# Will this change to a Trainium2 kernel pass its check?

The kernel runs 3 model parts in a row (switch, bloom560, glmedge) on the 8 cores of one Trainium2 chip. It is written with Tile and Bass and kept as a source tree under src/, which a build step joins into one file. The check builds it, runs it in the instruction-level simulator with the race detector on, and compares the outputs with a reference. The source before the change passes.

## The change

~~~diff
--- a/src/bloom560/attention.py
+++ b/src/bloom560/attention.py
@@ -17,7 +17,7 @@
         if u % 4 == 0:
             self.wait_for(u // 4, Q, K)
         if u in (8, 9):
-            self.wait_for(3, Q if u == 8 else TURNED)
+            self.wait_for(3, K if u == 8 else TURNED)
         super().score(u)
     def turn(self, u, *only):
         if u == 1:
@@ -47,7 +47,7 @@
     k.dve.wait(k.nc.scalar, biases)
     k.dve.wait(k.nc.vector, biases)
     last = {}
-    zero, one, two, three = (Projection(k, c, banks, last) for c, banks in enumerate(((3, 1, 5, 7), (3, 1, 1, 3), (3, 1, 1, 1), (1, 3, 3, 3))))
+    zero, one, two, three = (Projection(k, c, banks, last) for c, banks in enumerate(((3, 1, 5, 7), (3, 1, 1, 3), (3, 1, 3, 3), (3, 1, 3, 3))))
     for m in (K, Q):
         zero.project(m)
         zero.take(m)
@@ -57,15 +57,15 @@
         (1, "score"): lambda: (one.take(K), one.project(Q)),
         (1, "mix"): zero.turn,
         (2, "score"): lambda: (one.take(Q), one.project(V)),
-        (3, "score"): lambda: (one.take(V), two.project(K)),
+        (3, "score"): lambda: one.take(V),
         (3, "turn"): one.turn,
-        (4, "score"): lambda: (two.take(K), two.project(Q)),
-        (5, "score"): lambda: (two.take(Q), two.project(V)),
-        (6, "score"): lambda: (two.take(V), three.project(K)),
-        (6, "turn"): two.turn,
+        (4, "score"): lambda: two.project(K),
+        (5, "score"): lambda: (two.take(K), two.project(Q)),
+        (6, "score"): lambda: (two.take(Q), two.project(V)),
+        (6, "mix"): lambda: (two.take(V), three.project(K)),
         (7, "score"): lambda: (three.take(K), three.project(Q)),
-        (7, "turn"): lambda: (three.take(Q), three.project(V)),
-        (7, "mix"): lambda: three.take(V),
-        (8, "score"): three.turn,
+        (7, "turn"): two.turn,
+        (8, "score"): lambda: (three.take(Q), three.project(V)),
+        (8, "mix"): lambda: (three.take(V), three.turn()),
     })
 
~~~

## Review

The change alters the bank tuples of Projections two and three, the hooks after units 3 to 8, and the wait before unit 8 in src/bloom560/attention.py. What do lines 1 to 80 of that file set for waits, banks and order?

~~~text
$ cat -n src/bloom560/attention.py | sed -n '1,80p'
1	from src.bloom560.qkv import K, Q, TURNED, V, Projection
2	from src.common.softmax import Units
3	class Attention(Units):
4	    order = [(h, 2 * c + i) for c in range(3) for h in range(2) for i in range(2)] + [(1, 7), (0, 7), (1, 6), (0, 6)]
5	    units = [(h, i, 128 * i + 128) for h, i in order]
6	    on_dve = (1, 3, 5, 7, 9, 11, 13)
7	    def __init__(self, k, projections):
8	        super().__init__(k)
9	        a, self.projections = k.a, projections
10	        self.key, self.v = a.k2, a.v2
11	        self.s, self.p, self.pt, self.nat, self.negm, self.rec, self.back = a.s2, a.p2, a.pt2, a.nat2, a.negm2, a.rec2, a.ident
12	    def wait_for(self, c, *what):
13	        for m in what:
14	            for counter, tick in self.projections[c].ticks[m]:
15	                counter.wait(self.k.nc.tensor, tick)
16	    def score(self, u):
17	        if u % 4 == 0:
18	            self.wait_for(u // 4, Q, K)
19	        if u in (8, 9):
20	            self.wait_for(3, Q if u == 8 else TURNED)
21	        super().score(u)
22	    def turn(self, u, *only):
23	        if u == 1:
24	            self.wait_for(0, V)
25	        super().turn(u, *only)
26	    def mix(self, u):
27	        if u % 4 == 0:
28	            self.wait_for(u // 4, TURNED)
29	        super().mix(u)
30	    def place(self, u):
31	        return 2 * self.units[u][0] + self.units[u][1] % 2
32	    def q(self, head, tile):
33	        return (self.k.a.qb2 if head else self.k.a.qa2)[:, 128 * tile : 128 * tile + 128]
34	    def bias(self, head, tile, n):
35	        return self.k.a.alibi2[:, head, 1024 - n : 1024]
36	    def weights(self, p, j):
37	        return p[:, 128 * j : 128 * j + 128]
38	    def sent(self, g, i, n, turned, on_act):
39	        pairs = []
40	        for h in range(2):
41	            lo, hi = max(i, 2 * h), min(i + n, 2 * h + 2)
42	            if lo < hi:
43	                out = self.k.a.mix2[64 * h : 64 * h + 64, 4 * (lo % 2) : 4 * (lo % 2 + hi - lo), 32 * g : 32 * g + 32]
44	                pairs.append((out, turned[:, 128 * (lo - i) : 128 * (hi - i)].rearrange("p (s j) -> p s j", j=32)))
45	        return pairs
46	def attention(k, biases):
47	    k.dve.wait(k.nc.scalar, biases)
48	    k.dve.wait(k.nc.vector, biases)
49	    last = {}
50	    zero, one, two, three = (Projection(k, c, banks, last) for c, banks in enumerate(((3, 1, 5, 7), (3, 1, 1, 3), (3, 1, 1, 1), (1, 3, 3, 3))))
51	    for m in (K, Q):
52	        zero.project(m)
53	        zero.take(m)
54	    zero.project(V)
55	    Attention(k, (zero, one, two, three)).run({
56	        (0, "score"): lambda: (zero.take(V), one.project(K)),
57	        (1, "score"): lambda: (one.take(K), one.project(Q)),
58	        (1, "mix"): zero.turn,
59	        (2, "score"): lambda: (one.take(Q), one.project(V)),
60	        (3, "score"): lambda: (one.take(V), two.project(K)),
61	        (3, "turn"): one.turn,
62	        (4, "score"): lambda: (two.take(K), two.project(Q)),
63	        (5, "score"): lambda: (two.take(Q), two.project(V)),
64	        (6, "score"): lambda: (two.take(V), three.project(K)),
65	        (6, "turn"): two.turn,
66	        (7, "score"): lambda: (three.take(K), three.project(Q)),
67	        (7, "turn"): lambda: (three.take(Q), three.project(V)),
68	        (7, "mix"): lambda: three.take(V),
69	        (8, "score"): three.turn,
70	    })
~~~

Lines 1 to 70 show that unit 8 waits on TensorE for the Q ticks of Projection three and unit 9 for its TURNED ticks, and that Projection takes a four-entry bank tuple. How does src/bloom560/qkv.py use the banks, the ticks and the shared dictionary last?

~~~text
$ cat -n src/bloom560/qkv.py | sed -n '1,80p'
1	from src.bloom560.config import KIN
2	from src.common.arena import BF
3	from src.common.kernel import ACTF, ALU
4	Q, K, V, TURNED = range(4)
5	N = 256
6	class Projection:
7	    def __init__(self, k, c, banks, last):
8	        self.k, self.c, self.banks, self.ticks, self.last = k, c, banks, {}, last
9	        self.cols, self.z = slice(N * c, N * c + N), getattr(k.a, f"zall2_{c}")[:].rearrange("p r k j -> p k r j")
10	    def bank(self, m):
11	        for counter, tick in self.last.get(self.banks[m], ()):
12	            counter.wait(self.k.nc.tensor, tick)
13	        return self.k.a.bank(self.banks[m])
14	    def project(self, m):
15	        a, nc = self.k.a, self.k.nc
16	        out = self.bank(m)[:, 0:N].rearrange("p (r j) -> p r j", r=8)
17	        for t in range(KIN):
18	            last = nc.tensor.matmul(out, a.wqkv2[:, t, m, :], self.z[:, t, :, :], start=t == 0, stop=t == KIN - 1)
19	        self.projected = self.k.pe(last)
20	    def take(self, m):
21	        k, a, v, s = self.k, self.k.a, self.k.nc.vector, self.k.nc.scalar
22	        bank, head_a, head_b = a.bank(self.banks[m])[:, 0:N], slice(0, 64), slice(64, 128)
23	        k.pe.wait(s if m == V else v, self.projected)
24	        if m == V:
25	            ticks = [(k.act, k.act(s.activation(a.vt2[:, self.cols], bank, ACTF.Identity, bias=a.bias2[:, 2:3])))]
26	        elif m == K:
27	            ticks = [(k.dve, k.dve(v.tensor_scalar(a.k2[:, self.cols], bank, a.bias2[:, 1:2], None, op0=ALU.add)))]
28	        else:
29	            k.pe.wait(s, self.projected)
30	            one = k.act(s.activation(a.qa2[head_a, self.cols], bank[head_a, :], ACTF.Identity, bias=a.bias2[head_a, 3:4], scale=0.125))
31	            two = k.dve(v.tensor_scalar(a.qb2[head_b, self.cols], bank[head_b, :], a.bias2[head_b, 0:1], 0.125, op0=ALU.add, op1=ALU.mult))
32	            ticks = [(k.act, one), (k.dve, two)]
33	        self.ticks[m] = self.last[self.banks[m]] = ticks
34	    def turn(self):
35	        k, a, c, nc = self.k, self.k.a, self.c, self.k.nc
36	        for counter, tick in self.ticks[V]:
37	            counter.wait(nc.tensor, tick)
38	        self.bank(TURNED)
39	        vt = a.bank(self.banks[TURNED], dtype=BF)[:, 0:N]
40	        for i in range(2):
41	            last = nc.tensor.transpose(vt[:, 128 * i : 128 * i + 128], a.vt2[:, N * c + 128 * i : N * c + 128 * i + 128], a.ident[:])
42	        k.pe.wait(nc.scalar, k.pe(last))
43	        out = a.v2[:, 2 * c : 2 * c + 2, :, 0:64]
44	        self.ticks[TURNED] = self.last[self.banks[TURNED]] = [(k.act, k.act(nc.scalar.copy(out, vt.rearrange("p (i h e) -> p i h e", i=2, h=2))))]
~~~

The bank tuples of attention.py line 50 go to Projection; the hooks of lines 55 to 70 are passed to run, which Attention takes from Units, imported from src/common/softmax.py. In what order does Units call score, turn, mix and the hooks, and which PSUM banks does each unit write?

~~~text
$ cat -n src/common/softmax.py | sed -n '1,80p'
1	from src.common.arena import BF
2	from src.common.kernel import ACTF, ALU
3	from src.common.warm import warm
4	COLUMNS = (slice(0, 65), slice(65, 130))
5	def spread(half, i, n, turned):
6	    if n == 4:
7	        return [(half.rearrange("p s (b j) -> p b s j", b=2), turned.rearrange("p (b s j) -> p b s j", b=2, s=8))]
8	    pairs, at = [], 0
9	    while n:
10	        m, b, s = 2 - i % 2 if n > 1 else 1, i // 2, 4 * (i % 2)
11	        pairs.append((half[:, s : s + 4 * m, 32 * b : 32 * b + 32], turned[:, at : at + 128 * m].rearrange("p (s j) -> p s j", j=32)))
12	        i, n, at = i + m, n - m, at + 128 * m
13	    return pairs
14	class Units:
15	    key = v = s = p = pt = nat = negm = rec = back = None
16	    units = on_dve = ()
17	    def __init__(self, k):
18	        self.k, self.t, self.last = k, {}, len(self.units) - 1
19	    def wait(self, engine, *key):
20	        counter, tick = self.t[key]
21	        counter.wait(engine, tick)
22	    def place(self, u):
23	        return self.units[u][1] % 4
24	    def mixed(self, u):
25	        return (6 + u // 4 % 2 if u < self.last else 7 - u // 4 % 2), self.place(u)
26	    def halves(self, u):
27	        n = self.units[u][2] // 128
28	        mid = (n + 1) // 2 if u == self.last else n
29	        return [(i, lo, hi, bank) for i, lo, hi, bank in ((0, 0, mid, 4 + u % 2), (1, mid, n, 0)) if lo < hi]
30	    def score(self, u):
31	        k, nc, (head, tile, n) = self.k, self.k.nc, self.units[u]
32	        if u >= 2:
33	            self.wait(nc.tensor, "max", u - 2)
34	        out = k.a.bank(2 * (u % 2), 2)
35	        for x in range(0, n, 512):
36	            last = nc.tensor.matmul(out[:, x : min(n, x + 512)], self.q(head, tile), self.key[:, x : min(n, x + 512)], start=True, stop=True)
37	        self.t["score", u] = k.pe, k.pe(last)
38	    def maximum(self, u):
39	        k, v, (head, tile, n) = self.k, self.k.nc.vector, self.units[u]
40	        self.wait(v, "score", u)
41	        if u >= 2:
42	            self.wait(v, "exp", u - 2, 0)
43	        self.t["max", u] = k.dve, k.dve(v.tensor_tensor_reduce(
44	            out=self.s[:, u % 2, 0:n], in0=k.a.bank(2 * (u % 2), 2)[:, 0:n], in1=self.bias(head, tile, n), scale=-1.0, scalar=3.0e38,
45	            op0=ALU.add, op1=ALU.min, accum_out=self.negm[:, u : u + 1],
46	        ))
47	    def exp(self, u):
48	        k, s = self.k, self.k.nc.scalar
49	        self.wait(s, "max", u)
50	        if u >= 2:
51	            self.wait(s, "turn", u - 2, 0)
52	        for i, lo, hi, _ in self.halves(u):
53	            x = slice(128 * lo, 128 * hi)
54	            self.t["exp", u, i] = k.act, k.act(s.activation(self.p[:, u % 2, x], self.s[:, u % 2, x], ACTF.Exp, bias=self.negm[:, u : u + 1], scale=-1.0))
55	    def turn(self, u, only=slice(None)):
56	        k, nc = self.k, self.k.nc
57	        for i, lo, hi, bank in self.halves(u)[only]:
58	            self.wait(nc.tensor, "exp", u, i)
59	            if u >= 2:
60	                self.wait(nc.tensor, *(("max", u - 1) if i else ("copy", u - 2, 0)))
61	            for j in range(lo, hi):
62	                last = nc.tensor.transpose(k.a.bank(bank, dtype=BF)[:, 128 * (j - lo) : 128 * (j - lo) + 128], self.weights(self.p[:, u % 2, :], j), k.a.ident[:])
63	            self.t["turn", u, i] = k.pe, k.pe(last)
64	    def copy(self, u):
65	        k, nc = self.k, self.k.nc
66	        on_dve = u in self.on_dve or u == self.last
67	        eng, c, copy = (nc.vector, k.dve, nc.vector.tensor_copy) if on_dve else (nc.scalar, k.act, nc.scalar.copy)
68	        for i, lo, hi, bank in self.halves(u):
69	            self.wait(eng, "turn", u, i)
70	            if u >= 2 and not i:
71	                self.wait(eng, "mix", u - 2)
72	            self.t["copy", u, i] = c, c(copy(self.pt[:, u % 2, 128 * lo : 128 * hi], k.a.bank(bank, dtype=BF)[:, 0 : 128 * (hi - lo)]))
73	    def mix(self, u):
74	        k, nc, (bank, place), taken = self.k, self.k.nc, self.mixed(u), COLUMNS[self.units[u][0]]
75	        if u % 4 == 0 and u >= 8:
76	            self.wait(nc.tensor, "sent", u - 8)
77	        if u == self.last:
78	            self.wait(nc.tensor, "sent", u - 7)
79	        out, v, n = k.a.bank(bank)[:, 128 * place : 128 * place + 65], self.v[:].rearrange("p j h e -> p j (h e)"), self.units[u][2] // 128
80	        for i, lo, hi, _ in self.halves(u):
~~~

Score of unit u writes bank 2*(u%2) and, where n exceeds 512 (from unit 8 on), its neighbour; qkv.py banks wait only on the dictionary last, turns use banks 4 and 5 and, for the second half of the last unit, bank 0; mixes use banks 6 and 7. In softmax.py from line 80, how does run interleave the stages and when is a hook called?

~~~text
$ cat -n src/common/softmax.py | sed -n '80,159p'
80	        for i, lo, hi, _ in self.halves(u):
81	            self.wait(nc.tensor, "copy", u, i)
82	            for j in range(lo, hi):
83	                last = nc.tensor.matmul(out, self.pt[:, u % 2, 128 * j : 128 * j + 128], v[:, j, taken], start=j == 0, stop=j == n - 1)
84	        self.t["mix", u] = k.pe, k.pe(last)
85	    def places(self, first, n):
86	        lo = min(self.mixed(u)[1] for u in range(first, first + n))
87	        return slice(lo, lo + n)
88	    def normalize(self, first, n):
89	        k, v, at = self.k, self.k.nc.vector, self.places(first, n)
90	        out = k.a.bank(self.mixed(first)[0]).rearrange("p (u e) -> p u e", u=4)[:, at, :]
91	        self.wait(v, "mix", first + n - 1)
92	        k.dve.wait(v, k.dve(v.reciprocal(self.rec[:, at], out[:, :, 64])))
93	        self.t["nat", first] = k.dve, k.dve(v.tensor_tensor(self.nat[:, at, :], out[:, :, 0:64], self.rec[:, at].unsqueeze(2).broadcast_to([128, n, 64]), op=ALU.mult))
94	    def send(self, first, n, on_act=False):
95	        k, nc, at, head = self.k, self.k.nc, self.places(first, n), self.units[first][0]
96	        self.wait(nc.tensor, "nat", first)
97	        turned = k.a.bank(self.mixed(first)[0], dtype=BF)[0:64, 0:512]
98	        for u in range(at.start, at.stop):
99	            last = nc.tensor.transpose(turned[:, 128 * u : 128 * u + 128], self.nat[:, u, :], self.back[:])
100	        eng, c = (nc.scalar, k.act) if on_act else (nc.vector, k.dve)
101	        k.pe.wait(eng, k.pe(last))
102	        for out, in_ in self.sent(first // 4, at.start, n, turned[:, 128 * at.start : 128 * at.stop], on_act):
103	            last = self.deliver(eng, head, out, in_, on_act)
104	        self.t["sent", first] = c, c(last)
105	    def deliver(self, eng, head, out, in_, on_act):
106	        return eng.copy(out, in_) if on_act else eng.tensor_copy(out, in_)
107	    def run(self, beside):
108	        n = self.last + 1
109	        for step in range(n):
110	            at = lambda place: beside[step, place]() if (step, place) in beside else None
111	            self.score(step)
112	            self.maximum(step)
113	            if step >= 1:
114	                self.exp(step - 1)
115	            at("score")
116	            if step >= 2:
117	                self.turn(step - 2)
118	                self.copy(step - 2)
119	            at("turn")
120	            if step >= 3:
121	                self.mix(step - 3)
122	            at("mix")
123	            if step % 4 == 3 and step >= 7:
124	                self.normalize(step - 7, 4)
125	            if step % 4 == 0 and step >= 8:
126	                self.send(step - 8, 4)
127	        self.exp(n - 1)
128	        self.turn(n - 2)
129	        self.copy(n - 2)
130	        self.turn(n - 1, slice(0, 1))
131	        self.mix(n - 3)
132	        self.turn(n - 1, slice(1, 2))
133	        self.copy(n - 1)
134	        warm(self.k, 1, 1)
135	        self.send(n - 8, 4)
136	        self.mix(n - 2)
137	        self.normalize(n - 4, 3)
138	        self.mix(n - 1)
139	        self.send(n - 4, 3, on_act=True)
140	        self.normalize(n - 1, 1)
141	        self.send(n - 1, 1)
142	        warm(self.k, 1, 5)
~~~

Run shows three.project(Q) after score 7, two.turn before three.take(Q) after score 8; both now name bank 3 and its last entry is Projection two's V. Hazards: overwritten bank 3, a race on it, score 8 over bank 1, waits that block, stale reads. Where in src/common are the arena, bank and the counter's wait set, and do they build one tensor per bank?

~~~text
$ grep -rnE 'def |psum|PSUM|class |tick' src/common
src/common/norm.py:3:def rstd(nc, out, var, eps):
src/common/norm.py:6:def mean_square(nc, engine, junk, x, n, out):
src/common/norm.py:12:def ln_stats(nc, stats, mv, chunks, eps):
src/common/warm.py:2:def warm(k, bank, n):
src/common/warm.py:6:def touch(k, pe="", act="", dve="", bank=7, spare=6):
src/common/arena.py:9:def nbytes(free, dtype):
src/common/arena.py:14:class Arena:
src/common/arena.py:15:    def __init__(self, tc, *plans):
src/common/arena.py:25:        self.ps = nc.alloc_psum_tensor("ps", [128, 4096], F32)
src/common/arena.py:26:    def first_column(self, name):
src/common/arena.py:31:    def bank(self, b, n=1, dtype=F32):
src/common/arena.py:34:def stack(base, *items, end=BYTES):
src/common/stream.py:2:class Stream:
src/common/stream.py:3:    def __init__(self, tc):
src/common/stream.py:7:    def reset(self):
src/common/stream.py:9:    def load(self, tensor, out, in_):
src/common/stream.py:19:def landed(engine, *tickets):
src/common/stream.py:20:    for sem, count in tickets:
src/common/stream.py:22:def rest(k, name):
src/common/order.py:2:class Counter:
src/common/order.py:3:    def __init__(self, tc, name, engine):
src/common/order.py:6:    def __call__(self, ins, by=1):
src/common/order.py:10:    def wait(self, engine, tick):
src/common/order.py:11:        if tick > self.seen.get(engine, 0):
src/common/order.py:12:            engine.wait_ge(self.sem, tick)
src/common/order.py:13:            self.seen[engine] = tick
src/common/order.py:14:    def reset(self):
src/common/order.py:16:def finished(k, counter, *names):
src/common/order.py:19:def section(k, name, **uses):
src/common/constants.py:21:def ramp(k, tile, fill, compare, pattern, base=0, step=1):
src/common/constants.py:23:def begin(k):
src/common/constants.py:33:def build(k):
src/common/constants.py:48:def sides(k, early):
src/common/constants.py:51:def build_rows(k):
src/common/columns.py:7:def direct(k, tile, name, n, first=0, rows=128):
src/common/columns.py:10:def load_turned(k):
src/common/columns.py:13:def turn(k, out):
src/common/columns.py:15:def turned(a, name, i=0):
src/common/exchange.py:5:def exchange(k, parts, **pattern):
src/common/exchange.py:12:def on_rank0(k, work):
(73 lines in all)
~~~

Bank 3 holds projected Q of Projection three when two.turn writes a bf16 view of it, so the simulator's handling of such bytes may decide the name of the outcome. Do the docs describe how the race detector orders accesses and how reads of PSUM are checked for bytes of another tensor?

~~~text
$ grep -rnE 'race detect|race_detect|[Uu]ninit|unwritten|never written|another tensor|NaN' docs
(library or docs, not printed)
~~~

Arena.bank at lines 31 to 33 of src/common/arena.py sits over one tensor ps of 128 by 4096 F32, allocated at line 25. Does bank take the same bytes for the F32 and BF views, so that two.turn writes where three.project(Q) wrote?

~~~text
$ cat -n src/common/arena.py | sed -n '1,60p'
1	from concourse import mybir
2	BF, F32, I32 = mybir.dt.bfloat16, mybir.dt.float32, mybir.dt.int32
3	SIZE = {BF: 2, F32: 4, I32: 4}
4	BYTES = 210_944
5	W0 = 0
6	WD2, WU2, WO2, WQ2 = 0, 65_536, 131_072, 147_456
7	A0 = 158_208
8	C0 = 206_848
9	def nbytes(free, dtype):
10	    n = SIZE[dtype]
11	    for x in free:
12	        n *= x
13	    return n
14	class Arena:
15	    def __init__(self, tc, *plans):
16	        nc = tc.nc
17	        nc.alloc_sbuf_tensor("arena", [128, BYTES], mybir.dt.uint8)
18	        base = nc.sbuf_base - BYTES
19	        self.plan = {}
20	        for plan in plans:
21	            for name, (offset, free, dtype) in plan.items():
22	                assert name not in self.plan and offset % 32 == 0 and offset + nbytes(free, dtype) <= BYTES, name
23	                self.plan[name] = (offset, free, dtype)
24	                setattr(self, name, nc.alloc_sbuf_tensor_at(name, [128, *free], dtype, offset=base + offset))
25	        self.ps = nc.alloc_psum_tensor("ps", [128, 4096], F32)
26	    def first_column(self, name):
27	        column = getattr(self, name)[:]
28	        while len(column.shape) > 2:
29	            column = column[:, 0]
30	        return column[:, 0:1]
31	    def bank(self, b, n=1, dtype=F32):
32	        view = self.ps[:, 512 * b : 512 * (b + n)]
33	        return view if dtype == F32 else view.bitcast(dtype)
34	def stack(base, *items, end=BYTES):
35	    plan, at = {}, base
36	    for name, free, dtype in items:
37	        plan[name] = (at, free, dtype)
38	        at += -(-nbytes(free, dtype) // 32) * 32
39	    assert at <= end, (items[-1][0], at, end)
40	    return plan
~~~

The grep in src/common named Counter at lines 2 to 14 of src/common/order.py, with wait skipped when a higher tick was already seen. Are the tick and the increment tied to one engine, so that a wait on a later tick of TensorE covers its earlier writes?

~~~text
$ cat -n src/common/order.py | sed -n '1,40p'
1	from contextlib import contextmanager
2	class Counter:
3	    def __init__(self, tc, name, engine):
4	        self.sem, self.engine, self.n = tc.alloc_semaphore(name), engine, 0
5	        self.seen = {}
6	    def __call__(self, ins, by=1):
7	        ins.then_inc(self.sem, by)
8	        self.n += by
9	        return self.n
10	    def wait(self, engine, tick):
11	        if tick > self.seen.get(engine, 0):
12	            engine.wait_ge(self.sem, tick)
13	            self.seen[engine] = tick
14	    def reset(self):
15	        self.n, self.seen = 0, {}
16	def finished(k, counter, *names):
17	    k.early.setdefault((counter.sem, counter.n), []).extend(getattr(k.a, x)[:] for x in names)
18	@contextmanager
19	def section(k, name, **uses):
20	    counters = dict(pe=k.pe, act=k.act, dve=k.dve, pool=k.pool)
21	    for c in counters.values():
22	        c.reset()
23	    k.stream.reset()
24	    k.early, done = {}, {}
25	    with k.tc.tile_critical(name=name, done=done):
26	        yield
27	        for which, names in uses.items():
28	            c = counters[which]
29	            assert c.n, (name, which)
30	            done.setdefault((c.sem, c.n), []).extend(getattr(k.a, x)[:] for x in names.split())
31	        for key, tensors in (*k.early.items(), *k.stream.done.items()):
32	            done.setdefault(key, []).extend(tensors)
~~~

The grep in docs pointed to docs/trainium-docs/memories/02-psum.md lines 169, 189 and 206 on the group check and bank conflicts. Would the simulator refuse a closed group overwritten by a transpose, or the read of the mixed bytes that follows?

~~~text
$ cat -n docs/trainium-docs/memories/02-psum.md | sed -n '155,230p'
(library or docs, not printed)
~~~

Page 02-psum.md describes a group check, no refusal of closed data overwritten, and PsumBankConflict for unordered accesses of two engines to one bank and quadrant. ACT's copy in two.turn and DVE's read in three.take(Q) share bank 3. Where does lib describe that conflict, and does it cover two reads?

~~~text
$ grep -rnE 'PsumBankConflict|BankConflict|bank_conflict' lib/concourse
(library or docs, not printed)
~~~

The grep pointed to lib/concourse/race_detector.pyi line 44, where PsumBankConflict is a kind of RaceCondition. Does that stub count two reads by different engines?

~~~text
$ cat -n lib/concourse/race_detector.pyi | sed -n '1,80p'
(library or docs, not printed)
~~~

The race_detector.pyi stub at lines 44 to 49 counts reads and ignores byte overlap. The order between ACT's copy and DVE's read of bank 3 turns on which engine waits on ACT after that copy; order.py line 25 opens a section as tile_critical. Do the docs say whether Tile adds waits or reorders instructions inside such a block?

~~~text
$ grep -rnE tile_critical docs
(library or docs, not printed)
~~~

docs/trainium-docs/programming-models/02-tile.md line 118 says that Tile does not order the instructions of one tile_critical body against each other by waits. The unordered ACT and DVE reads of bank 3 thus stay open beside the overwritten Q. Which of the two does the check report first?

## Verdict

1. The change moves Projection two's V and TURNED to bank 3 and Projection three's Q to bank 3, K to bank 1, and delays two.turn to (7,"turn").
2. Run order: three.project(Q) after score 7, two.turn in step 7, three.take(Q) after score 8. In qkv.py, bank() lines 11-12 wait on last[3], which is still two's V ticks, because line 33 sets last at take. Thus the transposes of line 41 overwrite the first 512 bytes of untaken Q, giving wrong qa2 and qb2.
3. Before, two TURNED and three Q shared bank 1, but two.turn ran at (6,"turn") and three.project(Q) later waited for its ACT tick.
4. Now ACT's copy (line 44) reads bank 3 on 128 partitions, and DVE's read (line 31) covers partitions 64-127. DVE waits on three.projected, on score 8 and on exp 6; exp 6 precedes the copy on ACT. Score 8 waits for max 6, Projection two's Q and K and three's K, none later than the copy. Nothing orders the two reads. The race_detector.pyi stub, lines 44-49, counts reads, and Tile does not order the instructions of one tile_critical body against each other by waits.
5. Closed: bank 1 under score 8 by three's K ticks (DVE); bank 3 under score 9 by TURNED; three.project(V) by Q ticks; no wait precedes its producer, so no deadlock.
6. The race detector likely raises PsumBankConflict during the run, before the wrong values are compared.

Forecast: data race.

## The check

~~~text
tile_stack_switch_bloom560_glmedge.py: 40 modules, 1742 lines
E   concourse.bass_interp.WorkerRaceCondition: Worker process crashed during simulation: 1 (exit code 1), 2 (exit code 1), 3 (exit code 1), 4 (exit code 1), 5 (exit code 1), 6 (exit code 1), 7 (exit code 1), 8 (exit code 1)
E   Worker 1 raised bass_rust.PsumBankConflict: PSUM bank conflict (core 0): DVE READ(ps) and the earlier Activation READ(ps) both use PSUM bank 3, partitions 64-95, and nothing orders them: the earlier instruction is Activation instruction #112 and engine DVE is only synchronized with Activation instructions through #111. Two engines may not access one 2048-byte PSUM bank within the same 32-partition quadrant at the same time, reads included and whether or not their bytes overlap (here partitions 0-127 on Activation and 64-127 on DVE): the bank is one single-ported RAM per partition and the hardware does not arbitrate. On trn2 the NEFF runs to completion and NRT reports TRAINIUM_NC_ERROR_TYPE_PSUM_COLLISION (NRT_EXEC_COMPLETED_WITH_ERR, code 1004), a colliding read can return corrupted data and a colliding Activation or DVE write is mostly dropped; measured for every pairing of a PE write, an Activation read or write and a DVE read or write in one block, clean across quadrants and across banks. Order the two with a semaphore wait, or put them on different banks. (neuron-cc's schedul
E   Prior Instruction I-2273 : ACT TensorCopy wait:S[pe]>=126 out=[dt.bfloat16@timed_kernel/v2_207_set+520:[[1040, 128], [65, 4], [1, 64]]] in=[dt.bfloat16@ps_set+3072:[[8192, 128], [1, 256]]]  update:S[act]++1 layer=timed_kernel
E   Current Instruction I-2289 : DVE TensorScalarPtr out=[dt.bfloat16@timed_kernel/qb2_204_set+66304:[[1024, 64], [1, 256]]] in=[dt.float32@ps_set+263680:[[4096, 64], [1, 256]], dt.float32@timed_kernel/bias2_233_set+256:[[4, 64], [1, 1]], 0.125] op0=AluOpType.add reverse0=False op1=AluOpType.mult reverse1=False apply_transpose=False is_tensor_scalar_addr=False is_scalar_tensor_tensor=False is_tensor_tensor_scan=False negate_second_output=False  update:S[dve]++1 layer=timed_kernel
E   Prior READ AP: PhysicalAccessPattern(ap=[[8192, 128], [1, 256]], offset=3072, dtype=dt.bfloat16, dynamic_ap_info=None, memref='ps', memsetref='ps_set', shape_register=None, bass_ap=None)
E   Current READ AP: PhysicalAccessPattern(ap=[[4096, 64], [1, 256]], offset=263680, dtype=dt.float32, dynamic_ap_info=None, memref='ps', memsetref='ps_set', shape_register=None, bass_ap=None)
E   Prior Instruction Traceback:
E     File "test_sim_stack_switch_bloom560_glmedge.py", line 1161, in test_tile_stack_switch_bloom560_glmedge
E       _rtest()
E     File "test_sim_stack_switch_bloom560_glmedge.py", line 867, in test_tile_stack_switch_bloom560_glmedge
E       _ret = tile_stack_switch_bloom560_glmedge_kernel(tc, ins, outs)
E     File "src/main.py:29, in tile_stack_switch_bloom560_glmedge_kernel
E       schedule__run(k)
E     File "src/schedule.py:22, in schedule__run
E       bloom560_sections__attend(k)
E     File "src/bloom560/sections.py:40, in bloom560_sections__attend
E       bloom560_attention__attention(k, biases)
E     File "src/bloom560/attention.py:55, in bloom560_attention__attention
E       bloom560_attention__Attention(k, (zero, one, two, three)).run({
E     File "src/common/softmax.py:119, in run
E       at("turn")
E     File "src/common/softmax.py:110, in <lambda>
E       at = lambda place: beside[step, place]() if (step, place) in beside else None
E     File "src/bloom560/qkv.py:44, in turn
E       self.ticks[bloom560_qkv__TURNED] = self.last[self.banks[bloom560_qkv__TURNED]] = [(k.act, k.act(nc.scalar.copy(out, vt.rearrange("p (i h e) -> p i h e", i=2, h=2))))]
E   Current Instruction Traceback:
E     File "test_sim_stack_switch_bloom560_glmedge.py", line 1161, in test_tile_stack_switch_bloom560_glmedge
E       _rtest()
E     File "test_sim_stack_switch_bloom560_glmedge.py", line 867, in test_tile_stack_switch_bloom560_glmedge
E       _ret = tile_stack_switch_bloom560_glmedge_kernel(tc, ins, outs)
E     File "src/main.py:29, in tile_stack_switch_bloom560_glmedge_kernel
E       schedule__run(k)
E     File "src/schedule.py:22, in schedule__run
E       bloom560_sections__attend(k)
E     File "src/bloom560/sections.py:40, in bloom560_sections__attend
E       bloom560_attention__attention(k, biases)
E     File "src/bloom560/attention.py:55, in bloom560_attention__attention
E       bloom560_attention__Attention(k, (zero, one, two, three)).run({
E     File "src/common/softmax.py:115, in run
E       at("score")
...
E       (8, "score"): lambda: (three.take(bloom560_qkv__Q), three.project(bloom560_qkv__V)),
E     File "src/bloom560/qkv.py:31, in take
E       two = k.dve(v.tensor_scalar(a.qb2[head_b, self.cols], bank[head_b, :], a.bias2[head_b, 0:1], 0.125, op0=common_kernel__ALU.add, op1=common_kernel__ALU.mult))
E   (The other workers' errors are in this exception's `raised`, and on stderr.)
1 failed
~~~

## Finding the cause

The check reported PsumBankConflict on bank 3: DVE's read at qkv.py line 31 is not ordered after ACT's copy at line 44. Those lines answer which came first. Does exchanging two.turn and three.project(Q) in step 7 restore both the order and the untaken Q?

The message names ACT's copy of Projection two's TURNED (qkv.py line 44) and DVE's read of Projection three's Q (line 31), both in PSUM bank 3. The changed hooks project three's Q into bank 3 at (7,"score") and run two.turn there at (7,"turn"). The Q projection therefore waits on last[3] while it still holds two's V ticks, not the later copy. DVE's take at (8,"score") waits on that projection, and maximum(8) on score 8 and exp 6, all free of the copy. The transposes also overwrite part of the untaken Q. Exchanging the two makes three.project(Q) wait for the copy's tick through last[3], and DVE waits for that projection, so both faults close.

~~~diff
--- a/src/bloom560/attention.py
+++ b/src/bloom560/attention.py
@@ -63,8 +63,8 @@
         (5, "score"): lambda: (two.take(K), two.project(Q)),
         (6, "score"): lambda: (two.take(Q), two.project(V)),
         (6, "mix"): lambda: (two.take(V), three.project(K)),
-        (7, "score"): lambda: (three.take(K), three.project(Q)),
-        (7, "turn"): two.turn,
+        (7, "score"): lambda: (three.take(K), two.turn()),
+        (7, "turn"): lambda: three.project(Q),
         (8, "score"): lambda: (three.take(Q), three.project(V)),
         (8, "mix"): lambda: (three.take(V), three.turn()),
     })
~~~

The check likely passes. TensorE waits for two's V tick before the transposes and for ACT's copy before three's Q projection; ACT and DVE read Q from separate halves after that. No cycle of waits is expected, because the copy stands behind exp 6, whose producers all come earlier.

~~~text
tile_stack_switch_bloom560_glmedge.py: 40 modules, 1742 lines
Relative error of output 0 in the simulator: 4.140e-03
Relative error of output 1 in the simulator: 6.874e-03
Relative error of output 2 in the simulator: 7.983e-03
1 passed
~~~

## Why

In the changed src/bloom560/attention.py, Projection two's TURNED and Projection three's Q share bank 3 of ps. three.project(Q) ran at (7,"score"), before two.turn at (7,"turn"), so its wait through last[3] could cover only two's V ticks. Nothing then ordered DVE's read of Q (qkv.py line 31) after ACT's copy (line 44). The first run raised PsumBankConflict on exactly these two reads; with the two hooks exchanged, the second run passed. The failing order also lets two.turn's transposes overwrite part of the untaken Q; the first run stopped at the conflict, so the runs do not isolate the overwrite.

In the source before and in the version that passed, three.project(Q) followed two.turn and waited, through their shared bank's entry in last, for ACT's copy; in the failing version it preceded two.turn.

Read before the verdict: src/bloom560/attention.py:1-80, src/bloom560/qkv.py:1-80, src/common/softmax.py:1-80, src/common/softmax.py:80-159, src/common/arena.py:1-60, src/common/order.py:1-40, docs/trainium-docs/memories/02-psum.md:155-230, lib/concourse/race_detector.pyi:1-80.
